# Will this change to a Trainium2 kernel pass its check?

The kernel runs 3 model parts in a row (pythia1b, helium, granmoe) on the 8 cores of one Trainium2 chip. It is written with Tile and Bass and kept as a source tree under src/, which a build step joins into one file. The check builds it, runs it in the instruction-level simulator with the race detector on, and compares the outputs with a reference. The source before the change passes.

## The change

~~~diff
--- a/src/common/vectors.py
+++ b/src/common/vectors.py
@@ -16,16 +16,14 @@
     biases, count, raw = k.small["biases"], k.small["rest"], k.a["bias_raw"]
     for name, column in (("b_q", B_Q), ("b_k", B_K)):
         v = k.ins["pythia1b_" + name].rearrange("(t p) -> p t", p=P)
-        yield biases.mark(k.sp.dma_start(out=raw[:, column : column + 2], in_=v, allow_slow_non_contiguous=True))
+        yield biases.mark(k.act.dma_start(out=raw[:, column : column + 2], in_=v, allow_slow_non_contiguous=True))
     for name, column, width in (("b_v", B_V, 2), ("b_up", B_UP, 8), ("b_o", B_O, 2), ("b_down", B_DOWN, 2)):
         v = k.ins["pythia1b_" + name].rearrange("(p j) -> p j", p=P)
-        yield biases.mark(k.sp.dma_start(out=raw[:, column : column + width], in_=v))
+        yield biases.mark(k.act.dma_start(out=raw[:, column : column + width], in_=v))
     for n, name in enumerate(("cos", "sin")):
-        yield count.mark(k.sp.dma_start(out=k.a["g_trig"][:, n, :], in_=k.ins["granmoe_" + name].broadcast_to([P, 32])))
-    rank = k.sp.partition_id()
-    k.is_root = rank < 1
-    own = k.ins["pythia1b_x"][:, bass.ds(rank * OWN, OWN)].rearrange("(n p) d -> p n d", p=96)
-    yield count.mark(k.sp.dma_start(out=k.a["x_own"], in_=own))
+        yield count.mark(k.act.dma_start(out=k.a["g_trig"][:, n, :], in_=k.ins["granmoe_" + name].broadcast_to([P, 32])))
+    own = k.ins["pythia1b_x"][:, bass.ds(k.act.partition_id() * OWN, OWN)].rearrange("(n p) d -> p n d", p=96)
+    yield count.mark(k.act.dma_start(out=k.a["x_own"], in_=own))
 def spread_gains(k):
     k.bank(3)
     k.hold(k.pe, k.small["gains"].now())
--- a/src/pythia1b/prompt.py
+++ b/src/pythia1b/prompt.py
@@ -11,7 +11,7 @@
     norm.emit(k)
     vectors.spread_gains(k)
     warm(k, 52)
-def projections(k):
+def projections(k, small_loads):
     filled = {}
     for n in spread.ROW_ORDER:
         for pair in range(2):
@@ -19,6 +19,7 @@
     rope.tables(k)
     for pair in range(8):
         spread.evacuate(k, pair, filled[pair])
+        next(small_loads)
         for d in (2 * pair, 2 * pair + 1):
             project.values(k, d)
             if d == 15:
@@ -30,6 +31,7 @@
         if pair < 6:
             for n in spread.ROW_ORDER:
                 filled[pair + 2] = spread.transpose(k, n, pair + 2)
+    list(small_loads)
     k.k_filled = k.done("pe", last)
     project.evacuate(k)
 def attention_and_up(k):
--- a/src/schedule.py
+++ b/src/schedule.py
@@ -19,6 +19,7 @@
         section.finish("w_o w_down", k.down_a_done)
         section.finish("x w_v w_q w_k h_a h_m", k.up_done)
         section.finish("w_gate", k.gate_up_done)
+        k.is_root = k.sp.partition_id() < 1
         store.rows_landed(k, section, "rows_b", "rows_b", exchange.sent(k, "part_h1"))
         section.finish("rows_a", k.piece_a[1])
     store.prompt_rows(k, 1, "rows_b")
@@ -41,14 +42,9 @@
     projections = load.projections(k)
     k.stream.feed(projections[:1], k.loaded["x0"])
     k.stream.feed(projections[1:2], k.loaded["x1"])
-    small = vectors.load_rest(k)
-    for big in projections[2:] + load.up(k):
-        k.stream.feed([big])
-        next(small, None)
-    list(small)
-    k.stream.feed(load.out(k) + g_load.projections(k) + g_load.past(k, "k_past", "k_past"))
+    k.stream.feed(projections[2:] + load.up(k) + load.out(k) + g_load.projections(k) + g_load.past(k, "k_past", "k_past"))
     prompt.front(k)
-    prompt.projections(k)
+    prompt.projections(k, vectors.load_rest(k))
     up = h_load.up_low(k) + h_load.up_high(k)
     k.stream.feed(h_load.gate(k) + up[:1], k.k_filled)
     prompt.attention_and_up(k)
~~~

## Review

The diff moves the small bias, trig and x_own loads of vectors.load_rest from the SP queue to the ACT queue, the first eight of them into the pair loop of projections and the ninth, x_own, into list(small_loads) behind it. The first question, from the hunk in src/common/vectors.py, is who waits on the marks "biases" and "rest", and which code in that file reads bias_raw, g_trig and x_own.

~~~text
$ cat -n src/common/vectors.py | sed -n '1,75p'
1	from concourse import bass
2	from src.common.kit import ALU
3	from src.common.shapes import OWN, P
4	from src.pythia1b.plan import B_DOWN, B_K, B_O, B_OUT, B_Q, B_UP, B_V
5	def load_gains(k):
6	    count = k.small["gains"]
7	    for n, name in enumerate(("g_a", "b_a", "g_m", "b_m")):
8	        v = k.ins["pythia1b_" + name].rearrange("(r c) -> r c", c=1024)
9	        count.mark(k.act.dma_start(out=k.a["rows_ln"][2 * n : 2 * n + 2, :], in_=v))
10	    for row, name in ((0, "helium_g_m"), (8, "granmoe_g_a")):
11	        v = k.ins[name].rearrange("(r c) -> r c", c=OWN)
12	        count.mark(k.act.dma_start(out=k.a["rows_rms"][row : row + v.shape[0], :], in_=v))
13	    for n, name in enumerate(("cos", "sin")):
14	        k.small["trig"].mark(k.act.dma_start(out=k.a["trig_raw"][:, :, n, :], in_=k.ins["pythia1b_" + name].rearrange("(n p) e -> p n e", p=P)))
15	def load_rest(k):
16	    biases, count, raw = k.small["biases"], k.small["rest"], k.a["bias_raw"]
17	    for name, column in (("b_q", B_Q), ("b_k", B_K)):
18	        v = k.ins["pythia1b_" + name].rearrange("(t p) -> p t", p=P)
19	        yield biases.mark(k.sp.dma_start(out=raw[:, column : column + 2], in_=v, allow_slow_non_contiguous=True))
20	    for name, column, width in (("b_v", B_V, 2), ("b_up", B_UP, 8), ("b_o", B_O, 2), ("b_down", B_DOWN, 2)):
21	        v = k.ins["pythia1b_" + name].rearrange("(p j) -> p j", p=P)
22	        yield biases.mark(k.sp.dma_start(out=raw[:, column : column + width], in_=v))
23	    for n, name in enumerate(("cos", "sin")):
24	        yield count.mark(k.sp.dma_start(out=k.a["g_trig"][:, n, :], in_=k.ins["granmoe_" + name].broadcast_to([P, 32])))
25	    rank = k.sp.partition_id()
26	    k.is_root = rank < 1
27	    own = k.ins["pythia1b_x"][:, bass.ds(rank * OWN, OWN)].rearrange("(n p) d -> p n d", p=96)
28	    yield count.mark(k.sp.dma_start(out=k.a["x_own"], in_=own))
29	def spread_gains(k):
30	    k.bank(3)
31	    k.hold(k.pe, k.small["gains"].now())
32	    out, column = k.a.bf16(3, P, 88), 0
33	    for name, rows, lanes in (("rows_ln", 8, 8), ("rows_rms", 12, 2)):
34	        source = k.a[name].rearrange("r (q j) -> r j q", j=lanes)
35	        for j in range(lanes):
36	            first = column + rows * j
37	            last = k.pe.transpose(out[:, first : first + rows], source[:, j, :], k.a["ident"][:rows, :rows])
38	        column += rows * lanes
39	    k.hold(k.act, k.done("pe", last))
40	    for first, width, lanes in ((0, 64, 8), (64, 24, 2)):
41	        sorted_in = k.a["gains"][:, first : first + width].rearrange("p (r j) -> p j r", j=lanes)
42	        last = k.act.copy(sorted_in, out[:, first : first + width].rearrange("p (j r) -> p j r", j=lanes))
43	    k.gains_made = k.done("act", last)
44	    k.release(3, k.gains_made)
45	def widen_biases(k):
46	    raw, wide = k.a["bias_raw"], k.a["bias"]
47	    k.hold(k.pool, k.small["biases"].now())
48	    k.settle("pool", k.pool.tensor_copy(wide[:, :B_OUT], raw[:, :B_OUT]))
49	    total = k.pool.tensor_tensor(wide[:, B_OUT:], wide[:, B_O:B_DOWN], wide[:, B_DOWN:B_OUT], ALU.add)
50	    k.biases_made = k.done("pool", total)
~~~

The lines show one waiter here: widen_biases (line 47) holds the pool engine on small["biases"].now(), then copies bias_raw; six of nine yields mark that counter. No reader of g_trig or x_own appeared. From the diff's second hunk, where do front, projections and attention_and_up in src/pythia1b/prompt.py place widen_biases relative to the pair loop that now issues the loads?

~~~text
$ cat -n src/pythia1b/prompt.py | sed -n '1,75p'
1	from src.common import vectors
2	from src.common.warm import warm
3	from src.granmoe import prepare
4	from src.pythia1b import attend, mlp, norm, project, rope, spread
5	UP_BANKS = (6, 7, 0, 2, 3, 4, 7, 0)
6	def front(k):
7	    k.h_a_ready, k.h_m_ready, k.hid_ready, k.turned = [None] * 16, [None] * 16, {}, []
8	    vectors.widen_biases(k)
9	    k.act.preload_act_table_set("natural_log_exp_and_others")
10	    warm(k, 44)
11	    norm.emit(k)
12	    vectors.spread_gains(k)
13	    warm(k, 52)
14	def projections(k):
15	    filled = {}
16	    for n in spread.ROW_ORDER:
17	        for pair in range(2):
18	            filled[pair] = spread.transpose(k, n, pair)
19	    rope.tables(k)
20	    for pair in range(8):
21	        spread.evacuate(k, pair, filled[pair])
22	        for d in (2 * pair, 2 * pair + 1):
23	            project.values(k, d)
24	            if d == 15:
25	                k.v_filled = k.done("pe", k.v_last)
26	            last = project.channels(k, "w_q", d, project.Q_BANK)
27	            if d == 15:
28	                k.q_filled = k.done("pe", last)
29	            last = project.channels(k, "w_k", d, project.K_BANK)
30	        if pair < 6:
31	            for n in spread.ROW_ORDER:
32	                filled[pair + 2] = spread.transpose(k, n, pair + 2)
33	    k.k_filled = k.done("pe", last)
34	    project.evacuate(k)
35	def attention_and_up(k):
36	    def up(f):
37	        filled[f] = mlp.up(k, f, 1, UP_BANKS[f])
38	    filled = {}
39	    up(0)
40	    up(1)
41	    swapped = [rope.swap(k, name, bank, made[0]) for name, bank, made in (("q_t", 2, k.q_made), ("k_t", 3, k.k_made))]
42	    for name, bank, mark in (("q_t", 2, swapped[0]), ("k_t", 3, swapped[1])):
43	        k.turned.append(rope.turn(k, name, bank, mark))
44	    up(2)
45	    up(3)
46	    banks = (4, 5, 1)
47	    scored = [attend.scores(k, n, banks[n]) for n in range(3)]
48	    powers = [attend.softmax(k, n, banks[n], scored[n]) for n in range(3)]
49	    divided = [attend.divide(k, n, powers[n]) for n in range(3)]
50	    k.act.preload_act_table_set("gelu_apprx_tanh_and_others")
51	    k.softmax_done = divided[-1]
52	    up(4)
53	    up(5)
54	    for f in range(6):
55	        mlp.gelu(k, f, 1, UP_BANKS[f], filled[f])
56	    copied = [attend.transpose(k, m, (5, 1, 6)[m], divided[-1]) for m in range(3)]
57	    up(6)
58	    up(7)
59	    for e in range(2):
60	        attend.mix(k, e, 2 + e, copied[-1])
61	    for f in (6, 7):
62	        mlp.gelu(k, f, 1, UP_BANKS[f], filled[f])
63	def down_second_half(k):
64	    steps = prepare.fold_weights(k)
65	    for d in range(16):
66	        bank = 4 + d % 4
67	        mlp.keep_part(k, d, "send_b", bank, mlp.down(k, d, 1, bank))
68	        if d > 1:
69	            for _ in range(1 + d % 2):
70	                next(steps, None)
71	    k.parts_b = (k.now("act"), k.now("dve"))
~~~

Line 8 puts widen_biases first in front, and eight of the nine changed loads are issued by next(small_loads) in the loop at line 20 and the ninth behind it, which schedule.py runs after front. Which definitions do hold, mark and now have in src/?

~~~text
$ grep -rnE 'def (now|mark|hold|done|settle|wait)\b|small\[|\.small =|small=' src
src/common/kit.py:15:        self.small = {name: Count(self, "small_" + name, step=16) for name in ("gains", "trig", "biases", "rest")}
src/common/kit.py:21:    def hold(self, engine, *marks):
src/common/kit.py:23:    def done(self, engine, inst):
src/common/kit.py:25:    def settle(self, engine, inst):
src/common/kit.py:29:    def now(self, engine):
src/common/order.py:10:    def mark(self, inst):
src/common/order.py:14:    def now(self):
src/common/order.py:63:def hold(k, engine, marks):
src/common/vectors.py:6:    count = k.small["gains"]
src/common/vectors.py:14:        k.small["trig"].mark(k.act.dma_start(out=k.a["trig_raw"][:, :, n, :], in_=k.ins["pythia1b_" + name].rearrange("(n p) e -> p n e", p=P)))
src/common/vectors.py:16:    biases, count, raw = k.small["biases"], k.small["rest"], k.a["bias_raw"]
src/common/vectors.py:31:    k.hold(k.pe, k.small["gains"].now())
src/common/vectors.py:47:    k.hold(k.pool, k.small["biases"].now())
src/pythia1b/rope.py:6:    k.hold(k.pe, k.small["trig"].now())
src/pythia1b/finish.py:8:    k.hold(k.pe, k.small["rest"].now())
src/granmoe/prepare.py:61:    k.hold(k.dve, k.gains_made, k.small["rest"].now(), k.loaded["g_wq"], k.loaded["g_wk"], k.loaded["g_wv"])
~~~

The grep placed Count.mark and now at src/common/order.py:10 and 14, hold at line 63, and readers of "rest" at finish.py:8 and prepare.py:61. It did not show what now() returns. From these lines: does now() yield the count marked so far, and how does hold treat a value of zero?

~~~text
$ cat -n src/common/order.py | sed -n '1,80p'
1	from typing import NamedTuple
2	ENGINES = ("pe", "act", "dve", "pool", "sp")
3	class Mark(NamedTuple):
4	    sem: object
5	    value: int
6	    section: str | None
7	class Count:
8	    def __init__(self, k, name, step=1):
9	        self.k, self.sem, self.step, self.value = k, k.tc.alloc_semaphore(name), step, 0
10	    def mark(self, inst):
11	        inst.then_inc(self.sem, self.step)
12	        self.value += self.step
13	        return self.now()
14	    def now(self):
15	        return Mark(self.sem, self.value, self.k.section.name)
16	class Bank:
17	    def __init__(self, number):
18	        self.number, self.free = number, ()
19	class Section:
20	    def __init__(self, k, name, ends):
21	        self.k, self.name, self.ends, self.finished = k, name, ends, {}
22	    def finish(self, names, *marks):
23	        for name in names.split():
24	            self.finished[name] = marks
25	    def __enter__(self):
26	        k = self.k
27	        assert k.section is None
28	        k.section, k.seen = self, {}
29	        for count in k.all_counts():
30	            count.value = 0
31	        for bank in k.banks:
32	            bank.free = ()
33	        k.a.touched.clear()
34	        k.loaded.clear()
35	        self.done = {}
36	        k.tc.no_sync_barrier()
37	        self.critical = k.tc.tile_critical(name=self.name, done=self.done)
38	        self.critical.__enter__()
39	        return self
40	    def __exit__(self, kind, value, trace):
41	        k = self.k
42	        if kind is None:
43	            self.list_done()
44	        k.section = None
45	        stop = self.critical.__exit__(kind, value, trace)
46	        if kind is None:
47	            k.tc.no_sync_barrier()
48	        return stop
49	    def list_done(self):
50	        k = self.k
51	        ends = [k.counts[name].now() for name in self.ends if k.counts[name].value]
52	        lists = {(m.sem, m.value): [] for marks in self.finished.values() for m in marks}
53	        free = {f"bank{b.number}": b.free for b in k.banks}
54	        for name in sorted(k.a.touched):
55	            marks = self.finished.get(name) or free.get(name) or ends
56	            for mark in marks:
57	                assert mark.section == self.name, f"{name}: finished at a mark of section {mark.section}"
58	                lists.setdefault((mark.sem, mark.value), []).append(k.a.whole(name))
59	        for c in k.all_counts():
60	            if c.value:
61	                lists.setdefault((c.sem, c.value), [])
62	        self.done.update(lists)
63	def hold(k, engine, marks):
64	    for mark in marks:
65	        if mark is None:
66	            continue
67	        assert mark.section in (None, k.section.name), f"a mark of section {mark.section} is waited for in {k.section.name}"
68	        key = (id(engine), id(mark.sem))
69	        if k.seen.get(key, 0) < mark.value:
70	            engine.wait_ge(mark.sem, mark.value)
71	            k.seen[key] = mark.value
~~~

Lines 14-15 return the value marked so far, reset to zero at line 30, and line 69 emits wait_ge only if seen is below it; a zero mark emits nothing. Open: does the schedule named in the diff run front before any load_rest step in the same section?

~~~text
$ cat -n src/schedule.py | sed -n '1,80p'
1	from src.common import consts, exchange, store, vectors
2	from src.common.exchange import arrival
3	from src.common.fold import rows_from_tiles
4	from src.granmoe import body as g_body
5	from src.granmoe import finish as g_finish
6	from src.granmoe import load as g_load
7	from src.granmoe import prepare, project
8	from src.helium import body as h_body
9	from src.helium import load as h_load
10	from src.pythia1b import finish, load, prompt, second
11	def run(k):
12	    with k.open("constants", ends=("pool",)):
13	        consts.emit(k)
14	        prepare.constants(k)
15	    with k.open("stack") as section:
16	        layer_one(k)
17	        layer_two(k)
18	        layer_three(k)
19	        section.finish("w_o w_down", k.down_a_done)
20	        section.finish("x w_v w_q w_k h_a h_m", k.up_done)
21	        section.finish("w_gate", k.gate_up_done)
22	        store.rows_landed(k, section, "rows_b", "rows_b", exchange.sent(k, "part_h1"))
23	        section.finish("rows_a", k.piece_a[1])
24	    store.prompt_rows(k, 1, "rows_b")
25	    with k.open("rows") as section:
26	        store.rows_landed(k, section, "rows_a", "rows_a")
27	    store.prompt_rows(k, 0, "rows_a")
28	    with k.open("final"):
29	        g_finish.fold(k, 1)
30	        exchange.all_sent(k)
31	    store.decoded(k)
32	    for n in range(2):
33	        with k.open(f"last{n}") as section:
34	            store.rows_landed(k, section, f"rows_h{n}", f"rows_h{n}")
35	        store.helium_rows(k, n)
36	def layer_one(k):
37	    x = load.prompt(k)
38	    k.stream.load(k.act, *x[1])
39	    k.stream.feed([x[0], x[2]])
40	    vectors.load_gains(k)
41	    projections = load.projections(k)
42	    k.stream.feed(projections[:1], k.loaded["x0"])
43	    k.stream.feed(projections[1:2], k.loaded["x1"])
44	    small = vectors.load_rest(k)
45	    for big in projections[2:] + load.up(k):
46	        k.stream.feed([big])
47	        next(small, None)
48	    list(small)
49	    k.stream.feed(load.out(k) + g_load.projections(k) + g_load.past(k, "k_past", "k_past"))
50	    prompt.front(k)
51	    prompt.projections(k)
52	    up = h_load.up_low(k) + h_load.up_high(k)
53	    k.stream.feed(h_load.gate(k) + up[:1], k.k_filled)
54	    prompt.attention_and_up(k)
55	    k.hold(k.pool, k.softmax_done)
56	    project.clear(k)
57	    prompt.down_second_half(k)
58	    exchange.scatter_parts(k, "part_b", "send_b", "recv_b", *k.parts_b)
59	    second.turn_keys(k)
60	    exchange.signal(k, "turned", k.keys_read)
61	    k.stream.feed(up[1:2], arrival(k, "part_b"), exchange.sent(k, "part_b"))
62	    prepare.repeat_keys(k)
63	    k.folded_b = finish.fold(k, 1, "b", 4)
64	    exchange.gather(k, "y", exchange.flat(k.a["own_b"]), k.a["recv_y"], k.folded_b, arrival(k, "turned"))
65	    second.up_first_half(k)
66	    k.stream.feed(up[2:] + h_load.down(k), arrival(k, "y"), exchange.sent(k, "y"), k.up_done)
67	    second.down_first_half(k)
68	    exchange.scatter_parts(k, "part_a", "send_a", "recv_a", *k.parts_a)
69	    k.stream.feed(g_load.past(k, "v_past", "v_stage") + g_load.output(k), arrival(k, "part_a"), exchange.sent(k, "part_a"))
70	def layer_two(k):
71	    h_body.gate_and_up(k)
72	    exchange.to_root(k, [exchange.rows_job(k, "rows_b", "piece_b", "rows_b", k.piece_b[1], arrival(k, "part_a"))])
73	    exchange.signal(k, "gated", k.gate_up_done)
74	    h_body.down_first(k)
75	    exchange.gather(k, "x", k.a["send_x"], k.a["recv_x"], k.shared, k.parts_cleared)
76	    h_body.down_lane(k, 0)
77	    exchange.scatter_lane(k, "part_h0", "send_h", 0, "recv_h0", *k.parts_h, arrival(k, "gated"))
78	    k.values_made = [prepare.sort_values(k, engine, lane) for engine, lane in (("dve", 0), ("dve", 1), ("act", 2))]
79	    h_body.down_lane(k, 1)
80	    k.values_made.append(prepare.sort_values(k, "act", 3))
~~~

Independent of the schedule lines, the diff names bias_raw, x_own, g_trig and is_root, and vectors.py:50 sets biases_made. Where are the tiles placed and which lines read them, so that what the unguarded pool copy of line 48 in vectors.py meets can be judged, and which lines read is_root?

~~~text
$ grep -rnE 'bias_raw|x_own|g_trig|is_root|biases_made|a\["bias"\]' src
src/common/vectors.py:16:    biases, count, raw = k.small["biases"], k.small["rest"], k.a["bias_raw"]
src/common/vectors.py:24:        yield count.mark(k.sp.dma_start(out=k.a["g_trig"][:, n, :], in_=k.ins["granmoe_" + name].broadcast_to([P, 32])))
src/common/vectors.py:26:    k.is_root = rank < 1
src/common/vectors.py:28:    yield count.mark(k.sp.dma_start(out=k.a["x_own"], in_=own))
src/common/vectors.py:46:    raw, wide = k.a["bias_raw"], k.a["bias"]
src/common/vectors.py:50:    k.biases_made = k.done("pool", total)
src/common/store.py:9:    k.sp.dma_start(out=out, in_=k.a[rows], cond=k.is_root)
src/common/store.py:11:    k.sp.dma_start(out=k.outs[1][96 * n : 96 * n + 96, :], in_=k.a[f"rows_h{n}"], cond=k.is_root)
src/pythia1b/mlp.py:18:    out, bias = k.a.f32(bank, P, HALF), k.a["bias"][:, B_UP + f : B_UP + f + 1]
src/pythia1b/project.py:26:    k.hold(k.act, k.q_filled, k.biases_made)
src/pythia1b/project.py:27:    k.hold(k.dve, k.k_filled, k.biases_made)
src/pythia1b/project.py:29:        bias = k.a["bias"][:, B_Q + e : B_Q + e + 1]
src/pythia1b/project.py:32:        bias = k.a["bias"][:, B_K + e : B_K + e + 1]
src/pythia1b/plan.py:33:    ("x_own", "act", 66176, (96, 4, OWN), BF16, "front", "gate_up"),
src/pythia1b/plan.py:39:    ("bias_raw", "const", 864, (P, 20), BF16, "front", "final"),
src/pythia1b/finish.py:12:            x = k.a["x_own"][:, 2 * half + n, :].rearrange("p (q j) -> p j q", j=2)[:, j, :]
src/pythia1b/finish.py:22:    tmp, bias = k.a["fold_tmp"], k.a["bias"][:, B_OUT + j : B_OUT + j + 1]
src/pythia1b/attend.py:48:    mixed = k.done("act", k.act.activation(k.a["mix_t"][:, e, :], out, ACT.Identity, bias=k.a["bias"][:, B_V + e : B_V + e + 1], scale=1.0))
src/granmoe/plan.py:19:    ("g_trig", "const", 3264, (P, 2, 32), BF16, "front", "final"),
src/granmoe/prepare.py:48:        trig = k.a["g_trig"][:, n, :].unsqueeze(1).unsqueeze(1).broadcast_to([P, TILES, 2, 32])
~~~

Line 50 of schedule.py runs front before the changed line 51, so widen_biases holds on zero and line 48 copies bias_raw first; const offset 864 of plan.py:33-39 holds it, and is_root is read in store.py:9-11. Still open: what do Tile and the simulator report for a read of unwritten SBUF, and in which library files?

~~~text
$ grep -rnE '[Uu]ninit|unwritten|never written|not been written|before (it is |being )?writ|read.before|nan_fill|fill.*nan' lib/concourse
(library or docs, not printed)
~~~

Separately from the library question, the allocator that backs k.a["bias_raw"] decides whether the bytes at const offset 864 are written beforehand. From the "const" and "touched" names printed, which lines of src/ place tiles in the "const" pool and touch or clear them?

~~~text
$ grep -rnE '"const"|touched|memset|memzero' src
src/common/arena.py:7:ZONES = {"const": (0, 7168), "w1": (7168, 61440), "w2": (68608, 32768), "w3": (101376, 40960), "act": (142336, 70400)}
src/common/arena.py:31:        self.tensors, self.touched = {}, set()
src/common/arena.py:33:        self.touched.add(name)
src/common/arena.py:43:        self.touched.add(f"bank{bank}")
src/common/arena.py:47:        self.touched.add(f"bank{bank}")
src/common/order.py:33:        k.a.touched.clear()
src/common/order.py:54:        for name in sorted(k.a.touched):
src/common/consts.py:9:    ("ident", "const", 1856, (P, P), BF16, "front", "final"),
src/common/consts.py:10:    ("ones", "const", 2112, (P, P), BF16, "front", "final"),
src/common/consts.py:11:    ("causal", "const", 2368, (P, P), BF16, "front", "final"),
src/common/consts.py:12:    ("turn", "const", 2624, (64, 64), BF16, "front", "final"),
src/common/consts.py:13:    ("eps", "const", 2752, (P, 1), F32, "front", "final"),
src/common/consts.py:14:    ("eps_ln", "const", 2784, (P, 1), F32, "front", "final"),
src/common/consts.py:20:    k.settle("pool", pool.memset(a["ident"], 0.0))
src/common/consts.py:22:    pool.memset(a["eps_ln"], EPS_LN)
src/common/consts.py:23:    pool.memset(a["eps"], EPS)
src/common/consts.py:24:    pool.memset(a["ones"], 1.0)
src/common/consts.py:25:    k.settle("pool", pool.memset(a["causal"], 0.0))
src/common/consts.py:28:    k.settle("pool", pool.memset(a["turn"], 0.0))
src/pythia1b/plan.py:36:    ("gains", "const", 0, (P, 88), F32, "front", "final"),
src/pythia1b/plan.py:37:    ("rows_ln", "const", 4096, (8, 1024), BF16, "front", "front"),
src/pythia1b/plan.py:38:    ("rows_rms", "const", 6144, (12, OWN), BF16, "front", "front"),
src/pythia1b/plan.py:39:    ("bias_raw", "const", 864, (P, 20), BF16, "front", "final"),
src/pythia1b/plan.py:40:    ("bias", "const", 928, (P, 20), F32, "front", "final"),
src/pythia1b/plan.py:41:    ("stats", "const", 1024, (P, 2, 4, 6), F32, "front", "front"),
src/pythia1b/plan.py:42:    ("moments", "const", 1312, (P, 2, 2), F32, "front", "front"),
src/pythia1b/plan.py:43:    ("norm_scale", "const", 1344, (P, 3), F32, "front", "front"),
src/pythia1b/plan.py:44:    ("act_sums", "const", 1376, (P, 4), F32, "front", "front"),
src/pythia1b/plan.py:45:    ("row_max", "const", 1408, (P, 3, 2), F32, "front", "attend"),
src/pythia1b/plan.py:46:    ("row_sum", "const", 1440, (P, 3, 2), F32, "front", "attend"),
src/pythia1b/plan.py:47:    ("trig_raw", "const", 1472, (P, 3, 2, 32), BF16, "front", "front"),
src/granmoe/project.py:9:    k.pool.memset(k.a["g_x"], 0.0)
src/granmoe/project.py:10:    k.cleared = k.settle("pool", k.pool.memset(k.a["g_mix"], 0.0))
src/granmoe/plan.py:19:    ("g_trig", "const", 3264, (P, 2, 32), BF16, "front", "final"),
src/granmoe/plan.py:20:    ("parity", "const", 2816, (P, PAIRS, 2, 2), F32, "front", "final"),
src/granmoe/plan.py:21:    ("pick_new", "const", 3008, (NEW + 1, P), BF16, "front", "final"),
src/granmoe/plan.py:22:    ("g_x", "const", 3392, (P, TILES, PADDED), BF16, "up", "decode"),
src/granmoe/plan.py:33:    ("g_mix", "const", 3904, (P, 16, 2, 2), BF16, "up", "decode"),
src/granmoe/prepare.py:9:    k.settle("pool", k.pool.memset(parity, 0.0))
src/granmoe/prepare.py:10:    k.settle("pool", k.pool.memset(parity[0:64, :, 0, :], 1.0))
(44 lines in all)
~~~

The grep pointed to lib/concourse/bass_interp_rust.pyi:453-462, where the uninitialised-read check is on by default and raises for unwritten bytes or another tensor's. In src/, the printed memset lines name other const tiles than bias_raw, though four lines were cut. How does arena.py, named in that grep, make k.a tiles, and does it fill them?

~~~text
$ cat -n src/common/arena.py | sed -n '1,60p'
1	import math
2	from contextlib import contextmanager
3	from concourse import mybir
4	BF16, F32 = mybir.dt.bfloat16, mybir.dt.float32
5	WIDTH = {BF16: 2, F32: 4}
6	PHASES = ("front", "qk", "attend", "up", "down_b", "down_a", "fold", "gate_up", "hdown", "decode", "final")
7	ZONES = {"const": (0, 7168), "w1": (7168, 61440), "w2": (68608, 32768), "w3": (101376, 40960), "act": (142336, 70400)}
8	TOTAL = 212736
9	BANKS = 8
10	class Buffer:
11	    def __init__(self, name, zone, offset, shape, dtype, first, last):
12	        self.name, self.shape, self.dtype = name, shape, dtype
13	        self.bytes = math.prod(shape[1:]) * WIDTH[dtype]
14	        self.start = ZONES[zone][0] + offset
15	        self.span = range(PHASES.index(first), PHASES.index(last) + 1)
16	        assert offset % 32 == 0 and offset + self.bytes <= ZONES[zone][1], f"{name}: does not fit its zone"
17	    def clashes(self, other):
18	        bytes_meet = self.start < other.start + other.bytes and other.start < self.start + self.bytes
19	        return bytes_meet and self.span.start < other.span.stop and other.span.start < self.span.stop
20	class Arena:
21	    def __init__(self, nc, base, banks, plans):
22	        self.nc, self.base, self.bank = nc, base, banks
23	        self.buffers = {}
24	        for plan in plans:
25	            for row in plan:
26	                new = Buffer(*row)
27	                assert new.name not in self.buffers, f"{new.name}: placed twice"
28	                for old in self.buffers.values():
29	                    assert not new.clashes(old), f"{new.name} and {old.name} share bytes in one phase"
30	                self.buffers[new.name] = new
31	        self.tensors, self.touched = {}, set()
32	    def __getitem__(self, name):
33	        self.touched.add(name)
34	        return self.whole(name)
35	    def whole(self, name):
36	        if name.startswith("bank"):
37	            return self.bank[int(name[4:])][:, :]
38	        if name not in self.tensors:
39	            b = self.buffers[name]
40	            self.tensors[name] = self.nc.alloc_sbuf_tensor_at(name, list(b.shape), b.dtype, offset=self.base + b.start)
41	        return self.tensors[name][tuple(slice(None) for _ in self.buffers[name].shape)]
42	    def f32(self, bank, parts, *dims):
43	        self.touched.add(f"bank{bank}")
44	        flat = self.bank[bank][:parts, : math.prod(dims)]
45	        return _shaped(flat, dims)
46	    def bf16(self, bank, parts, *dims):
47	        self.touched.add(f"bank{bank}")
48	        n = math.prod(dims)
49	        flat = self.bank[bank][:parts, : (n + 1) // 2].bitcast(BF16)
50	        return _shaped(flat[:, :n], dims)
51	def _shaped(flat, dims):
52	    if len(dims) == 1:
53	        return flat
54	    names = "abcd"[: len(dims)]
55	    pattern = f"p ({' '.join(names)}) -> p {' '.join(names)}"
56	    return flat.rearrange(pattern, **dict(zip(names[1:], dims[1:])))
57	@contextmanager
58	def open_arena(nc, plans):
59	    from contextlib import ExitStack
60	    with ExitStack() as stack:
~~~

Independent of arena.py, the zero-mark read could also be stopped at build or reported as a race. In lib/concourse/tile.py, what does Tile raise when a tile is read before a write, or when accesses inside a tile_critical lack an order between engines?

~~~text
$ grep -rnE 'def tile_critical|raise .*(read|writ|race|critical|order)|reads? .*(no|nothing|never|before).*(writ|wrote)' lib/concourse/tile.py
(nothing)
~~~

Line 40 of arena.py allocates each buffer at a fixed offset without a fill, and lines 28-29 forbid shared bytes in one phase, so bias_raw (front to final) shares none. The grep in tile.py matched no line. In the simulator stubs, is the race detector applied during execution, beside the check for unwritten reads, or earlier?

~~~text
$ grep -rnE '[Rr]ace|uninit' lib/concourse/bass_interp_rust.pyi
(library or docs, not printed)
~~~

The other side is when ACT starts the first load compared with the pool copy. The first load follows spread.evacuate, named in prompt.py line 21. Which waits does src/pythia1b/spread.py put before that evacuation, and which engine does it use?

~~~text
$ grep -rnE 'def |hold|k\.(act|pool|dve|pe|sp)\.' src/pythia1b/spread.py
6:def bank_of(pair):
8:def transpose(k, n, pair):
9:    k.hold(k.pe, k.normed[n])
15:        last = k.pe.transpose(out[:, d % 2, n * P : (n + 1) * P], x[:, d // LANES, d % LANES, :], k.a["ident"])
17:def evacuate(k, pair, filled):
19:    k.hold(k.dve, filled, k.gains_made)
22:        k.h_a_ready[d] = k.done("dve", k.dve.tensor_scalar(k.a["h_a"][:, d, :], out[:, d % 2, :], gain, bias, ALU.mult, ALU.add))
23:    k.hold(k.act, k.h_a_ready[2 * pair + 1])
26:        k.h_m_ready[d] = k.done("act", k.act.activation(k.a["h_m"][:, d, :], out[:, d % 2, :], ACT.Identity, bias=bias, scale=gain))
~~~

The stubs name a race detector attribute on the simulator beside the unwritten-read check, but did not show which reports first. spread.py:17-26 shows evacuate holding DVE on the transposes and gains_made, then ACT on h_a_ready, so the first new load stands behind both on ACT. Does the check of the changed kernel stop at the pool copy of bias_raw, vectors.py:48?

## Verdict

1. The change moves the nine load_rest steps from SP, issued before prompt.front, to ACT, issued inside prompt.projections: one after each of the eight spread.evacuate calls, and the ninth, x_own, behind the loop in list(small_loads).
2. Before, list(small) at schedule.py:48 preceded line 50. Six marks of step 16 (kit.py:15) had raised "biases" to 96 when front called widen_biases (prompt.py:8), so vectors.py:47 made pool wait for 96.
3. Now load_rest has not begun there. Count.now (order.py:14-15) gives 0, reset at order.py:30, and order.py:69 emits no wait. Pool copies bias_raw at vectors.py:48 unguarded.
4. bias_raw has const bytes 864 to 904 from front to final (plan.py:39). arena.py:28-29 forbids another buffer there in any shared phase, and arena.py:40 does not fill it. Its readers and writers in the grep over src/ are vectors.py:16-22 and 46-48.
5. The first load stands on ACT behind h_a_ready (spread.py:23), which needs transposes of normalized rows and gains_made (spread.py:9, 19). The pool copy has no such wait, so it likely runs first and reads unwritten bytes; the simulator raises on those by default.
6. A data race report instead stays possible, as the copy and the later DMA are unordered; the read likely meets the other check first.
7. The "rest" readers (finish.py:8, prepare.py:61) likely come after the loop; which functions hold these two lines was not printed. is_root is set at the end of "stack"; whether store.rows_landed needs it was not read. Both stay open, with less weight.

Forecast: bad read.

## The check

~~~text
tile_stack_pythia1b_helium_granmoe.py: 42 modules, 1441 lines
E   concourse.bass_interp.WorkerFailure: Worker process crashed during simulation: 1 (exit code 1), 2 (exit code 1), 3 (exit code 1), 4 (exit code 1), 5 (exit code 1), 6 (exit code 1), 7 (exit code 1), 8 (exit code 1)
E   Worker 1 raised RuntimeError: Attempt to read data for sbuf tensor timed_kernel/bias_raw_203 (id: 29) accessed memory that's uninitialized [len(self.mem_ids) = 106]
E   caused by RuntimeError: in instruction I-205: OpDebugInfo(OpDebugInfoData { op_name: None, tensorizer_id: None, filename: Some("tile_stack_pythia1b_helium_granmoe.py"), lineno: Some(449), bass_funcname: Some("common_vectors__widen_biases"), kernel_name: Some("test_tile_stack_pythia1b_helium_granmoe:timed_kernel"), 
E   (The other workers' errors are in this exception's `raised`, and on stderr.)
1 failed
~~~

## Finding the cause

The output answers the question: the run stopped with an unwritten read of bias_raw in widen_biases, and the arena gave it no other owner. The cure likely moves widen_biases behind list(small_loads). From that: which lines of src/ issue work on the pool engine, or hold on a pool mark, so that a later place disturbs none of them?

~~~text
$ grep -rnE 'k\.pool|"pool"|biases_made|widen_biases' src
src/schedule.py:12:    with k.open("constants", ends=("pool",)):
src/schedule.py:51:    k.hold(k.pool, k.softmax_done)
src/common/order.py:2:ENGINES = ("pe", "act", "dve", "pool", "sp")
src/common/consts.py:17:    return k.pool.affine_select(out=ap, in_=ap, pattern=[[-step, ap.shape[-1]]], base=-shift, channel_multiplier=1, compare_op=OPS.not_equal, fill=value)
src/common/consts.py:19:    pool, a = k.pool, k.a
src/common/consts.py:20:    k.settle("pool", pool.memset(a["ident"], 0.0))
src/common/consts.py:25:    k.settle("pool", pool.memset(a["causal"], 0.0))
src/common/consts.py:28:    k.settle("pool", pool.memset(a["turn"], 0.0))
src/common/consts.py:29:    k.settle("pool", diagonal(k, a["turn"], 32, -1.0))
src/common/consts.py:30:    k.settle("pool", diagonal(k, a["turn"], -32, 1.0))
src/common/vectors.py:43:def widen_biases(k):
src/common/vectors.py:45:    k.hold(k.pool, k.small["biases"].now())
src/common/vectors.py:46:    k.settle("pool", k.pool.tensor_copy(wide[:, :B_OUT], raw[:, :B_OUT]))
src/common/vectors.py:47:    total = k.pool.tensor_tensor(wide[:, B_OUT:], wide[:, B_O:B_DOWN], wide[:, B_DOWN:B_OUT], ALU.add)
src/common/vectors.py:48:    k.biases_made = k.done("pool", total)
src/common/exchange.py:9:        self.total, self.own = 0, k.pool.remote_dma_broadcast_local_sem_inc
src/common/exchange.py:12:    k.hold(k.pool, *after)
src/common/exchange.py:16:    inst = k.pool.remote_dma_broadcast_einops(out, in_, port.arrived, port.sent, **pattern)
src/common/exchange.py:20:    for arm in k.pool.switch_core_id(n=NODE_CORES):
src/common/exchange.py:26:                k.pool.wait_ge(mark.sem, mark.value)
src/common/exchange.py:28:                k.pool.remote_dma(to(rank), source, port.arrived, port.sent, root.pnc, root.rid, mask)
src/common/exchange.py:30:                k.pool.sem_inc(port.arrived, sum(_engines(r) for r in range(CORES)) * len(transfers))
src/common/exchange.py:32:                k.pool.sem_inc(port.sent, (ALL_ENGINES - _engines(rank)) * len(transfers))
src/common/exchange.py:39:        k.hold(k.pool, sent(k, name))
src/common/exchange.py:48:    inst = k.pool.remote_sem_update_broadcast(port.arrived, port.sent)
src/pythia1b/project.py:26:    k.hold(k.act, k.q_filled, k.biases_made)
src/pythia1b/project.py:27:    k.hold(k.dve, k.k_filled, k.biases_made)
src/pythia1b/prompt.py:8:    vectors.widen_biases(k)
src/granmoe/project.py:9:    k.pool.memset(k.a["g_x"], 0.0)
src/granmoe/project.py:10:    k.cleared = k.settle("pool", k.pool.memset(k.a["g_mix"], 0.0))
src/granmoe/prepare.py:9:    k.settle("pool", k.pool.memset(parity, 0.0))
src/granmoe/prepare.py:10:    k.settle("pool", k.pool.memset(parity[0:64, :, 0, :], 1.0))
src/granmoe/prepare.py:11:    k.settle("pool", k.pool.memset(parity[64:128, :, 1, :], 1.0))
src/granmoe/prepare.py:12:    k.settle("pool", k.pool.memset(pick, 0.0))
src/granmoe/prepare.py:13:    k.settle("pool", diagonal(k, pick, NEW, 1.0, step=0))
src/granmoe/prepare.py:33:    k.hold(k.pool, k.keys_made)
src/granmoe/prepare.py:34:    k.keys_repeated = k.done("pool", k.pool.tensor_copy(k.a["keys_t"][:, :, PAST:], k.a["keys_t"][:, :, : COLUMNS - PAST]))
src/granmoe/attend.py:23:    k.hold(k.pool, k.done("dve", over_lanes))
src/granmoe/attend.py:24:    k.hold(k.dve, k.done("pool", k.pool.partition_all_reduce(top[:, 1, :], top[:, 0, :], P, bass_isa.ReduceOp.max)))
~~~

Apart from the pool list, the readers of the bias tile decide the latest place for widen_biases. From project.py:26-32, printed in the bias grep, and prompt.py's last line of projections: what does project.evacuate hold on, and do values or channels, called in the loop, read a bias?

~~~text
$ cat -n src/pythia1b/project.py | sed -n '1,40p'
1	from src.common.kit import ACT, ALU
2	from src.common.shapes import OWN, P, T, TILES, by_tile
3	from src.pythia1b.config import LANES, ROWS
4	from src.pythia1b.plan import B_K, B_Q
5	Q_BANK, K_BANK = 2, 4
6	def values(k, d):
7	    w = by_tile(k.a["w_v"], LANES)
8	    if d == 0:
9	        k.bank(0)
10	        k.bank(1)
11	    k.hold(k.pe, k.h_a_ready[d], k.loaded[f"w_v{d // 8}"])
12	    pair, single = k.a.f32(0, P, 2, OWN), k.a.f32(1, P, OWN)
13	    for n in range(ROWS):
14	        out = pair[:, n, :] if n < 2 else single
15	        k.v_last = k.pe.matmul(out, k.a["h_a"][:, d, n * P : (n + 1) * P], w[:, d, :], start=d == 0 and n != 1, stop=d == TILES - 1, skip_group_check=True)
16	def channels(k, name, d, bank):
17	    w = by_tile(k.a[name], LANES)
18	    k.hold(k.pe, k.loaded[f"{name}{d // 8}"])
19	    for e in range(2):
20	        if d == 0:
21	            k.bank(bank + e)
22	        last = k.pe.matmul(k.a.f32(bank + e, P, T), w[:, d, e * P : (e + 1) * P], k.a["h_a"][:, d, :], start=d == 0, stop=d == TILES - 1)
23	    return last
24	def evacuate(k):
25	    k.q_made, k.k_made = [None] * 2, [None] * 2
26	    k.hold(k.act, k.q_filled, k.biases_made)
27	    k.hold(k.dve, k.k_filled, k.biases_made)
28	    for e in range(2):
29	        bias = k.a["bias"][:, B_Q + e : B_Q + e + 1]
30	        k.q_made[e] = k.done("act", k.act.activation(k.a["q_t"][:, e, :], k.a.f32(Q_BANK + e, P, T), ACT.Identity, bias=bias, scale=1.0))
31	        k.release(Q_BANK + e, k.q_made[e])
32	        bias = k.a["bias"][:, B_K + e : B_K + e + 1]
33	        k.k_made[e] = k.done("dve", k.dve.tensor_scalar(k.a["k_t"][:, e, :], k.a.f32(K_BANK + e, P, T), bias, None, ALU.add))
34	        k.release(K_BANK + e, k.k_made[e])
35	    k.hold(k.act, k.v_filled)
36	    k.act.copy(k.a["v_r"][:, 0:2, :], k.a.f32(0, P, 2, OWN))
37	    k.v_ready = k.done("act", k.act.copy(k.a["v_r"][:, 2, :], k.a.f32(1, P, OWN)))
38	    k.release(0, k.v_ready)
39	    k.release(1, k.v_ready)
~~~

Independent of both, the verdict left open whether store.rows_landed needs is_root, now set in schedule.py just before its first call. From store.py:9-11, printed in the earlier grep: which functions read is_root, and does rows_landed?

~~~text
$ cat -n src/common/store.py | sed -n '1,30p'
1	from src.common.exchange import arrival
2	from src.granmoe.config import PADDED, SEQS
3	def rows_landed(k, section, name, rows, *more):
4	    k.hold(k.sp, arrival(k, name), *more)
5	    k.sp.clobber_nop([k.sp.lower_ap(k.a[rows])])
6	    section.finish(rows, k.done("sp", k.sp.nop()))
7	def prompt_rows(k, half, rows):
8	    out = k.outs[0].rearrange("(h n p) d -> h p n d", h=2, p=96)[half]
9	    k.sp.dma_start(out=out, in_=k.a[rows], cond=k.is_root)
10	def helium_rows(k, n):
11	    k.sp.dma_start(out=k.outs[1][96 * n : 96 * n + 96, :], in_=k.a[f"rows_h{n}"], cond=k.is_root)
12	def decoded(k):
13	    for i in range(4):
14	        (k.sp, k.act)[i % 2].dma_start(out=k.outs[2][:, 256 * i : 256 * i + 256], in_=k.a["g_out"][PADDED * i : PADDED * i + SEQS, :])
~~~

The cure edits prompt.py as it now stands with the change applied. Which exact lines of front and projections surround widen_biases, list(small_loads) and project.evacuate?

~~~text
$ cat -n src/pythia1b/prompt.py | sed -n '1,40p'
1	from src.common import vectors
2	from src.common.warm import warm
3	from src.granmoe import prepare
4	from src.pythia1b import attend, mlp, norm, project, rope, spread
5	UP_BANKS = (6, 7, 0, 2, 3, 4, 7, 0)
6	def front(k):
7	    k.h_a_ready, k.h_m_ready, k.hid_ready, k.turned = [None] * 16, [None] * 16, {}, []
8	    vectors.widen_biases(k)
9	    k.act.preload_act_table_set("natural_log_exp_and_others")
10	    warm(k, 44)
11	    norm.emit(k)
12	    vectors.spread_gains(k)
13	    warm(k, 52)
14	def projections(k, small_loads):
15	    filled = {}
16	    for n in spread.ROW_ORDER:
17	        for pair in range(2):
18	            filled[pair] = spread.transpose(k, n, pair)
19	    rope.tables(k)
20	    for pair in range(8):
21	        spread.evacuate(k, pair, filled[pair])
22	        next(small_loads)
23	        for d in (2 * pair, 2 * pair + 1):
24	            project.values(k, d)
25	            if d == 15:
26	                k.v_filled = k.done("pe", k.v_last)
27	            last = project.channels(k, "w_q", d, project.Q_BANK)
28	            if d == 15:
29	                k.q_filled = k.done("pe", last)
30	            last = project.channels(k, "w_k", d, project.K_BANK)
31	        if pair < 6:
32	            for n in spread.ROW_ORDER:
33	                filled[pair + 2] = spread.transpose(k, n, pair + 2)
34	    list(small_loads)
35	    k.k_filled = k.done("pe", last)
36	    project.evacuate(k)
37	def attention_and_up(k):
38	    def up(f):
39	        filled[f] = mlp.up(k, f, 1, UP_BANKS[f])
40	    filled = {}
~~~

Evacuate holds ACT and DVE on biases_made (project.py:26-27) and values and channels read no bias; the other pool uses do not lie inside projections as printed; rows_landed reads no is_root, prompt_rows and helium_rows do. Does moving widen_biases between list(small_loads) and project.evacuate let the check pass?

The message names a read of unwritten bytes of bias_raw in common_vectors__widen_biases. prompt.front calls widen_biases at prompt.py:8, and its line 45 in vectors.py holds pool on small["biases"].now(). The change deleted the loop and list(small) from schedule.py, so load_rest is only stepped at prompt.py:22 and 34, after front. At line 8 the count is still 0, order.py:69 emits no wait, and pool copies bias_raw before the ACT loads are issued. Moving the call behind list(small_loads) makes now() return 96, six marks of step 16, and still precedes project.evacuate, where ACT and DVE hold on biases_made. The loads stay on ACT, eight in the pair loop and the ninth in list(small_loads).

~~~diff
--- a/src/pythia1b/prompt.py
+++ b/src/pythia1b/prompt.py
@@ -5,7 +5,6 @@
 UP_BANKS = (6, 7, 0, 2, 3, 4, 7, 0)
 def front(k):
     k.h_a_ready, k.h_m_ready, k.hid_ready, k.turned = [None] * 16, [None] * 16, {}, []
-    vectors.widen_biases(k)
     k.act.preload_act_table_set("natural_log_exp_and_others")
     warm(k, 44)
     norm.emit(k)
@@ -32,6 +31,7 @@
             for n in spread.ROW_ORDER:
                 filled[pair + 2] = spread.transpose(k, n, pair + 2)
     list(small_loads)
+    vectors.widen_biases(k)
     k.k_filled = k.done("pe", last)
     project.evacuate(k)
 def attention_and_up(k):
~~~

The check likely passes: pool now waits for 96 on the bias semaphore, evacuate waits for pool, and the readers of "rest" are likely traced after projections. The least certain part is is_root, set late in the section named stack.

~~~text
tile_stack_pythia1b_helium_granmoe.py: 42 modules, 1441 lines
Relative error of output 0 in the simulator: 4.123e-03
Relative error of output 1 in the simulator: 4.886e-03
Relative error of output 2 in the simulator: 4.886e-03
1 passed
~~~

The fix was run again with one part left out at a time (lines of the changed kernel):
- src/pythia1b/prompt.py:8: needed; without it: E   concourse.bass_interp.WorkerFailure: Worker process crashed during simulation: 1 (exit code 1), 2 (exit code 1), 3 (exit code 1), 4 (exit code 1), 5 (exit code 1), 6 (exit code 1), 7 (exit code 1)
- src/pythia1b/prompt.py:35: needed; without it: E   AttributeError: 'common_kit__Kit' object has no attribute 'biases_made'. Did you mean: 'gains_made'?

## Why

In src/common/order.py, Count.now returns the value marked so far in the section, and hold emits no wait for zero. The change left widen_biases in prompt.front, but the load_rest loads that mark "biases" were first stepped later, in prompt.projections. At that call the count was 0, so pool's tensor_copy had no wait on "biases" before reading bias_raw; the run stopped with an uninitialized read of bias_raw in widen_biases. With the call moved behind list(small_loads), where the six marks give 96, and the loads still on ACT, the check passed. With the call in front left in place as well, workers crashed again; that printed line does not give the reason.

In these runs, widen_biases held when its now() was taken after all six "biases" marks had been traced, and failed when taken before the first.

Read before the verdict: src/common/vectors.py:1-75, src/pythia1b/prompt.py:1-75, src/common/order.py:1-80, src/schedule.py:1-80, src/common/arena.py:1-60.
